# Will this change to a Trainium2 kernel pass its check?

The kernel runs 3 model parts in a row (pythia, phi, minicpm) on the 8 cores of one Trainium2 chip. It is written with Tile and Bass and kept as a source tree under src/, which a build step joins into one file. The check builds it, runs it in the instruction-level simulator with the race detector on, and compares the outputs with a reference. The source before the change passes.

## The change

~~~diff
--- a/src/main.py
+++ b/src/main.py
@@ -13,8 +13,8 @@
     "pythia.third phi.turn0 phi.stats1",
     "phi.totals pythia.fifth",
     "phi.turn1 phi.qkv0 pythia.sixth minicpm.meet",
-    "phi.qkv1",
-    "phi.up phi.up_more pythia.end",
+    "phi.qkv1 pythia.end",
+    "phi.up phi.up_more",
     "minicpm.hand minicpm.fetch phi.down0",
     "minicpm.more pythia.store_last minicpm.ready phi.out0 minicpm.squares phi.down1",
     "minicpm.gate minicpm.start minicpm.rms phi.sum0 minicpm.project phi.root0",
--- a/src/pythia/down.py
+++ b/src/pythia/down.py
@@ -68,8 +68,11 @@
 def mine(k, i):
     return k.mine[i][:] if i < HANDED else k.rows_of[i].mine
 def sum_tile(k, i):
-    add_up = split_sum if i < HANDED else pair_sum
-    add_up(k, mine(k, i), received(k, i), k.two[:], k.xcols[:, i], k.bias[:])
+    operands = mine(k, i), received(k, i), k.two[:], k.xcols[:, i], k.bias[:]
+    if i < HANDED:
+        split_sum(k, *operands)
+    else:
+        pair_sum(k, *operands, letter="p")
 def leave(k, i, **last):
     rows, flow = k.rows_of[i], k.xch.flow()
     if i < HANDED:
~~~

## Review

The diff moves pythia.end one step earlier in src/main.py and gives pair_sum a letter "p" in sum_tile of src/pythia/down.py. This look reads around the second hunk: which functions does sum_tile call, and with which operands?

~~~text
$ cat -n src/pythia/down.py | sed -n '1,80p'
1	from src.common import pipeline
2	from src.common.base import CORES, OWN, P, PARTS, chunk_columns
3	from src.common.exchange import GatheredRows, Rows, hand_on
4	from src.common.order import hold
5	from src.common.partials import scatter
6	from src.common.pe import accumulate
7	from src.common.reduce import bias_sum, pair_sum, split_sum
8	from src.common.routes import pe_arms
9	from src.pythia.attention import owns_rest
10	from src.pythia.config import DOWN, HANDED, NF, NT, OW, SECTIONS
11	def down_matmuls(k, acc, i, c):
12	    ts = slice(i * P, (i + 1) * P)
13	    columns = lambda rows: chunk_columns(rows, c)
14	    hid = lambda f: (k.hid[f][:, ts], columns(DOWN.of(k.wdn, f)))
15	    accumulate(k, acc, [(k.mixT[:, j, ts], columns(k.wo[j][:])) for j in range(2)], last=False)
16	    accumulate(k, acc, [hid(f) for f in range(NF - 1)], first=False, last=False)
17	    for rank in pe_arms(k.nc):
18	        if owns_rest(rank, i):
19	            accumulate(k, acc, [(k.mixR[:, ts], columns(k.wo[2][:]))], first=False, last=False)
20	    return accumulate(k, acc, [hid(NF - 1)], first=False)
21	def project(k, section):
22	    first, to = SECTIONS[section]
23	    tiles = [k.bank("down", [P, CORES, OW], at=[section, n]) for n in range(2)]
24	    out = []
25	    for n, m in enumerate(range(first, to)):
26	        (i, c), acc = divmod(m, PARTS), tiles[n % 2][:]
27	        part = k.part[i % 2]
28	        products = lambda acc=acc, i=i, c=c: down_matmuls(k, acc, i, c)
29	        finished = [part] if c == PARTS - 1 or m == to - 1 else []
30	        finished += [tiles[n % 2]] if n + 2 >= to - first else []
31	        out.append((products, acc, part[:, :, c, :], finished))
32	    pipeline.run_rounding(k, f"down{section}", out, 2, whole=[*k.wdn, *k.wo, k.mixT, k.mixR, *k.hid])
33	def project_last(k):
34	    first, to = SECTIONS[-1]
35	    chunks = [(k.bank("down", [P, CORES, OW], at=[len(SECTIONS) - 1, n]), m % PARTS) for n, m in enumerate(range(first, to))]
36	    i, done, full, hands = first // PARTS, {}, 0, k.hands
37	    tokens, part = slice(i * P, (i + 1) * P), k.part[i % 2]
38	    def products(features, weights, start=False, stop=False):
39	        return [k.pe.matmul(acc[:], features, chunk_columns(weights, c), start=start, stop=stop) for acc, c in chunks]
40	    with k.tc.tile_critical(name="down_last", done=done):
41	        steps = [(k.mixT[:, j, tokens], k.wo[j][:]) for j in range(2)]
42	        steps += [(k.hid[f][:, tokens], DOWN.of(k.wdn, f)) for f in range(NF)]
43	        free = {0: k.wo[0], 1: k.wo[1]} | {b + 1: k.wdn[n] for n, (_, b) in enumerate(DOWN.cuts)}
44	        for n, (features, weights) in enumerate(steps[:-1]):
45	            *_, last = products(features, weights, start=n == 0)
46	            if n in free:
47	                last.then_inc(hands.full, 1)
48	                full += 1
49	                done[hands.full, full] = [free[n]]
50	        for rank in pe_arms(k.nc):
51	            if owns_rest(rank, i):
52	                products(k.mixR[:, tokens], k.wo[2][:])
53	        for inst in products(*steps[-1], stop=True):
54	            inst.then_inc(hands.full, 1)
55	        for n, (acc, c) in enumerate(chunks):
56	            k.act.wait_ge(hands.full, full + n + 1)
57	            k.copy("a", part[:, :, c, :], acc[:]).then_inc(hands.free, 1)
58	        done[hands.full, full + len(chunks)] = [k.wo[2], k.wdn[len(DOWN) - 1], k.mixT, k.mixR, *k.hid]
59	        done[hands.free, len(chunks)] = [*(acc for acc, _ in chunks), part]
60	def received(k, i):
61	    return k.recv[i % 2][:]
62	def send(k, i, settle=True):
63	    scatter(k, k.xch.flow(), received(k, i), k.part[i % 2])
64	    if i >= HANDED:
65	        hold(k.tc, k.xch.triggers[-1].ins, k.heir.seen[i % 2], "the buffer is free everywhere")
66	    if settle:
67	        k.xch.settle_broadcasts()
68	def mine(k, i):
69	    return k.mine[i][:] if i < HANDED else k.rows_of[i].mine
70	def sum_tile(k, i):
71	    add_up = split_sum if i < HANDED else pair_sum
72	    add_up(k, mine(k, i), received(k, i), k.two[:], k.xcols[:, i], k.bias[:])
73	def leave(k, i, **last):
74	    rows, flow = k.rows_of[i], k.xch.flow()
75	    if i < HANDED:
76	        hand_on(k, flow, rows.whole, mine(k, i))
77	        store(k, i)
78	    else:
79	        rows.keep(k.pool)
80	        k.xch.to_root([(flow, rows.pieces(0, OWN))], [(flow, [rows.whole])], **last)
~~~

The look showed sum_tile calling split_sum for i below HANDED and pair_sum otherwise; the listing stops at line 80 and shows no caller, and the bodies come from src/common/reduce.py (import at line 7). What does the letter argument of pair_sum select?

~~~text
$ cat -n src/common/reduce.py | sed -n '1,70p'
1	from src.common.base import CORES
2	def pair_sum(k, out, parts, two, *more, letter="v"):
3	    k.xch.reader(k.add(letter, two, parts[:, 0:2, :], parts[:, 2:4, :]))
4	    for r in range(4, CORES, 2):
5	        k.add(letter, two, two, parts[:, r : r + 2, :])
6	    total = two[:, 0, :]
7	    k.add(letter, total, total, two[:, 1, :])
8	    for addend in more[:-1]:
9	        k.add(letter, total, total, addend)
10	    k.add(letter, out, total, more[-1])
11	def split_sum(k, out, parts, two, *more):
12	    at = out.shape[-1] * 5 // 8
13	    for letter, cols in (("v", slice(0, at)), ("p", slice(at, None))):
14	        more_of = [addend[:, cols] for addend in more]
15	        pair_sum(k, out[:, cols], parts[:, :, cols], two[:, :, cols], *more_of, letter=letter)
16	def pe_sum(k, acc, parts, group=True, start=False):
17	    n = parts.shape[1]
18	    for r in range(n):
19	        close = dict(start=False, stop=r == n - 1) if group else dict(start=start and r == 0)
20	        k.xch.reader((k.pe.matmul if group else k.mm)(acc, k.ident[:], parts[:, r, :], **close))
21	def bias_sum(k, out, biases):
22	    k.add("p", out, biases[:, 0, :], biases[:, 1, :])
~~~

The line 7 import of src/pythia/down.py names pair_sum, split_sum and bias_sum. This look follows sum_tile and the functions around it: where are sum_tile, leave, project_last, pair_sum and the step named end called or defined in src/?

~~~text
$ grep -rnE 'sum_tile|down\.leave|\bleave\(|project_last|pair_sum|split_sum|def end\b|pythia\.end|"end"|down\.send' src
src/main.py:17:    "phi.up phi.up_more pythia.end",
src/pythia/down.py:7:from src.common.reduce import bias_sum, pair_sum, split_sum
src/pythia/down.py:33:def project_last(k):
src/pythia/down.py:70:def sum_tile(k, i):
src/pythia/down.py:71:    add_up = split_sum if i < HANDED else pair_sum
src/pythia/down.py:73:def leave(k, i, **last):
src/pythia/down.py:90:    sum_tile(k, 0)
src/pythia/down.py:91:    leave(k, 0)
src/pythia/down.py:94:    sum_tile(k, 1)
src/pythia/down.py:95:    leave(k, 1)
src/pythia/down.py:100:    project_last(k)
src/pythia/down.py:103:    sum_tile(k, 2)
src/pythia/down.py:104:    leave(k, 2)
src/pythia/down.py:105:def end(k):
src/pythia/down.py:106:    sum_tile(k, 3)
src/pythia/down.py:107:    leave(k, 3, last=True)
src/pythia/layer.py:14:    STAGES |= {"fifth": fifth, "sixth": sixth, "end": end, "store_last": store_last}
src/pythia/plan.py:45:    **{f"own{n}": held([P, OWN], "end" if n else "sixth end") for n in range(NT - HANDED)},
src/common/reduce.py:2:def pair_sum(k, out, parts, two, *more, letter="v"):
src/common/reduce.py:11:def split_sum(k, out, parts, two, *more):
src/common/reduce.py:15:        pair_sum(k, out[:, cols], parts[:, :, cols], two[:, :, cols], *more_of, letter=letter)
src/phi/layer.py:71:    STAGES |= {"sum0": sum0, "root0": lambda k: to_root(k, 0), "send": send, "end": end, "closed": lambda k: None}
src/phi/out.py:4:from src.common.reduce import pair_sum, pe_sum, split_sum
src/phi/out.py:19:    split_sum(k, xs, k.recv[0:n], k.two[0:n], k.total[0:n, 0, :])
src/phi/out.py:24:    pair_sum(k, k.rows_of[0].mine, k.recv[:], k.two[:], k.total[:, 0, :], letter="p")
src/phi/out.py:28:def end(k):
~~~

The letter picks the engine given to k.add, and the first add passes through k.xch.reader (src/common/reduce.py:2-10). The grep put end at src/pythia/down.py:105. How do the steps from line 76 on order sums, sends and flows?

~~~text
$ cat -n src/pythia/down.py | sed -n '73,125p'
73	def leave(k, i, **last):
74	    rows, flow = k.rows_of[i], k.xch.flow()
75	    if i < HANDED:
76	        hand_on(k, flow, rows.whole, mine(k, i))
77	        store(k, i)
78	    else:
79	        rows.keep(k.pool)
80	        k.xch.to_root([(flow, rows.pieces(0, OWN))], [(flow, [rows.whole])], **last)
81	def store(k, i):
82	    k.rows_of[i].store(k.xch, k.sp, k.out[i * P : (i + 1) * P, :])
83	def down(k):
84	    project(k, 0)
85	    k.rows_of = [*(Rows(x[:]) for x in k.heir.x), *(GatheredRows(k, k.own, n) for n in range(NT - HANDED))]
86	    shared = [recv[:] for recv in k.recv] + [rows.whole for rows in k.rows_of]
87	    k.xch.open(shared, 2 * NT, counted=NT, own_barrier=True)
88	    bias_sum(k, k.bias[:], k.bias16[:])
89	    send(k, 0)
90	    sum_tile(k, 0)
91	    leave(k, 0)
92	    send(k, 1)
93	def second(k):
94	    sum_tile(k, 1)
95	    leave(k, 1)
96	def third(k):
97	    project(k, 1)
98	    send(k, 2)
99	def fifth(k):
100	    project_last(k)
101	    send(k, 3, settle=False)
102	def sixth(k):
103	    sum_tile(k, 2)
104	    leave(k, 2)
105	def end(k):
106	    sum_tile(k, 3)
107	    leave(k, 3, last=True)
108	    k.xch.close()
109	    store(k, 2)
110	def store_last(k):
111	    store(k, 3)
~~~

The same grep put own{n} at src/pythia/plan.py:45 with lifetimes written as step names, so moving end moves lifetimes. What other memory is placed by the end step there?

~~~text
$ cat -n src/pythia/plan.py | sed -n '1,75p'
1	from src.common.arena import held
2	from src.common.base import CORES, D, F32, KD, OWN, P, PARTS
3	from src.pythia.config import DOWN, FQ, FU, HANDED, HC, HD, NF, NT, OW, QKV, ROT, SPLIT, T, UP
4	TILES = {
5	    "bqkv": held([P, 3, HC, HD], "head up"),
6	    "bup16": held([NF, P], "head two"),
7	    "bup": held([P, NF], "two rest", F32),
8	    "ga": held([P, KD, 2], "head two", F32),
9	    "gm16": held([P, 2, KD], "head"),
10	    "gm": held([P, 2, KD], "head two", F32),
11	    "trig": held([P, ROT, 2, NT], "head", F32),
12	    "cos2": held([P, NT, 2, ROT], "head up", F32),
13	    "sin2": held([P, NT, 2, ROT], "head up", F32),
14	    **{f"x{i}": held([P, D], "head") for i in range(NT)},
15	    "xn": held([P, D], "head two", bufs=2),
16	    "junk": held([P, SPLIT], "head"),
17	    "triples": held([P, 3 * 2 * D // 512], "head", F32, bufs=4),
18	    "acc": held([P, 2], "head", F32, bufs=4),
19	    "mv": held([P, 2], "head", F32, bufs=4),
20	    "rstd": held([P, 1], "head", F32, bufs=4),
21	    "haT": held([P, KD, T], "head two"),
22	    "hmT": held([P, KD, T], "head rest"),
23	    **QKV.tiles("wqkv", lambda n: [P, 3, n, FQ], "head two"),
24	    "rot": held([P, 2 * HC, 2 * ROT], "two up", F32, bufs=2),
25	    "qk": held([P, 2 * HC, HD], "two up", bufs=2),
26	    "turn_a": held([P, 2 * HC, 2 * ROT], "two up", F32, bufs=2),
27	    "turn_b": held([P, 2 * HC, 2 * ROT], "two up", F32, bufs=2),
28	    "qkT": held([P, 2 * HC, T], "head up"),
29	    "v": held([P, NT, HC, HD + 1], "head up"),
30	    "masked": held([P, T], "two up", F32, bufs=2),
31	    "nmax": held([P, 1], "two up", F32, bufs=4),
32	    "probs": held([P, T], "two up", bufs=2),
33	    "probsT": held([P, NT, P], "two up", bufs=2),
34	    "rinv": held([P, HC, 1], "two up", F32, bufs=4),
35	    "mix": held([P, 2, 3 * P], "head up"),
36	    "mixT": held([P, 2, T], "two fifth"),
37	    "mixR": held([P, T], "two fifth"),
38	    **UP.tiles("wup", lambda n: [P, n, FU], "head rest"),
39	    **{f"hid{f}": held([P, T], "up fifth") for f in range(NF)},
40	    **DOWN.tiles("wdn", lambda n: [P, n, D], "up fifth"),
41	    **{f"wo{j}": held([P, D], "up fifth") for j in range(3)},
42	    **{f"part{n}": held([P, CORES, PARTS, OW], "down end" if n else "down third") for n in range(2)},
43	    **{f"recv{n}": held([P, CORES, OWN], "down end" if n else "down sixth") for n in range(2)},
44	    **{f"mine{i}": held([P, OWN], "down fifth") for i in range(HANDED)},
45	    **{f"own{n}": held([P, OWN], "end" if n else "sixth end") for n in range(NT - HANDED)},
46	    "bias16": held([P, 2, OWN], "rest down"),
47	    "bias": held([P, OWN], "down end", F32),
48	    "xcols": held([P, NT, OWN], "rest end"),
49	    "two": held([P, 2, OWN], "down end", F32),
50	}
51	BANKS = {
52	    "warm": 3,
53	    "gains": 6,
54	    "rotary": 2,
55	    "qkv": ((0, 1), (2, 3), (4, 5), (0, 1)),
56	    "turn": {
57	        (0, 0): 4, (0, 2): 5, (0, 5): 6, (1, 0): 7, (1, 2): 4, (1, 5): 5, (0, 8): 6, (0, 12): 7, (0, 16): 4,
58	        (2, 0): 5, (2, 8): 6, (2, 16): 7, (3, 0): 6, (3, 16): 7, (3, 8): 6,
59	    },
60	    "heads": (0, 1, 5, 6),
61	    "scores": 2,
62	    "probs": 3,
63	    "values": 7,
64	    "mix": 6,
65	    "up_bias": 5,
66	    "up": (4, 5, 0, 1),
67	    "down": ((0, 1), (2, 3), (0, 1, 6)),
68	}
~~~

The grep over src/ found the plan string in src/main.py:17. What do the steps around it say about the order of pythia.end against phi.qkv1 and phi.up?

~~~text
$ cat -n src/main.py | sed -n '1,75p'
1	from src.common.program import run, shards_of
2	from src.minicpm.layer import MiniCPM
3	from src.phi.layer import Phi
4	from src.pythia.layer import Pythia
5	LAYERS = (Pythia, Phi, MiniCPM)
6	TIMELINE = (
7	    "pythia.head",
8	    "pythia.two",
9	    "pythia.up",
10	    "pythia.rest phi.fetch",
11	    "phi.hand pythia.down",
12	    "phi.stats0 pythia.second",
13	    "pythia.third phi.turn0 phi.stats1",
14	    "phi.totals pythia.fifth",
15	    "phi.turn1 phi.qkv0 pythia.sixth minicpm.meet",
16	    "phi.qkv1",
17	    "phi.up phi.up_more pythia.end",
18	    "minicpm.hand minicpm.fetch phi.down0",
19	    "minicpm.more pythia.store_last minicpm.ready phi.out0 minicpm.squares phi.down1",
20	    "minicpm.gate minicpm.start minicpm.rms phi.sum0 minicpm.project phi.root0",
21	    "minicpm.keys",
22	    "minicpm.att0 phi.send",
23	    "phi.store0 minicpm.att1",
24	    "minicpm.att2",
25	    "minicpm.values phi.end minicpm.mix phi.store1",
26	    "minicpm.ffn phi.closed",
27	)
28	def input_shard_spec():
29	    return shards_of(LAYERS)
30	def tile_stack_pythia_phi_minicpm_b_kernel(tc, ins, outs):
31	    run(tc, LAYERS, TIMELINE, ins, outs)
~~~

In src/main.py:14-18, pythia.end now follows phi.qkv1 instead of phi.up_more. Seven names in src/pythia/plan.py:42-49 live until end, and own1 lives in end alone. pythia.end also closes the exchange and stores rows 2. How does src/common/exchange.py order the receive, the sends to the root and the close?

~~~text
$ cat -n src/common/exchange.py | sed -n '1,80p'
1	from contextlib import contextmanager
2	from concourse import bass
3	from src.common.base import BF16, CORES, D, ENG, GROUPS, P
4	from src.common.order import free_of
5	from src.common.routes import arms
6	class Flow:
7	    def __init__(self, slot):
8	        self.slot = slot
9	        self.broadcast = 0
10	        self.pieces = 0
11	class Exchange:
12	    def __init__(self, tc, arena):
13	        self.tc, self.nc, self.arena, self.cc, self.ranks, self.triggers = tc, tc.nc, arena, None, {}, []
14	    def open(self, shared, flows, counted=1, own_barrier=False):
15	        self.collective = self.tc.collective(
16	            replica_groups=GROUPS, shared_outs=shared, sems=flows + counted, alternate_barrier_sems=own_barrier
17	        )
18	        self.cc = self.collective.__enter__()
19	        self.slots = list(self.cc.sems)
20	        self.spare = [self.slots.pop() for _ in range(counted)]
21	        self.sent = self.spare.pop() if counted else None
22	        self.triggers, self.sources, self.told, self.counted = [], [], 0, 0
23	    def close(self):
24	        assert not self.slots, "flows of the block that nothing uses"
25	        for view in self.sources:
26	            self.arena.check_view(view)
27	        self.collective.__exit__(None, None, None)
28	    @contextmanager
29	    def block(self, shared, flows, **kind):
30	        self.open(shared, flows, **kind)
31	        yield self
32	        self.close()
33	    def flow(self):
34	        return Flow(self.slots.pop(0))
35	    def _broadcast(self, flow, there, here, **word):
36	        flow.broadcast += self.cc.remote_dma_broadcast_einops(
37	            there, here, remote_sem=flow.slot, local_sem=self.sent, **word
38	        )
39	        self.triggers.append(self.cc.last_trigger)
40	        self.sources.append(here)
41	        self.counted += 1
42	    def scatter(self, flow, there, here, word, **sizes):
43	        self._broadcast(flow, there, here, rearrange=word, sizes=sizes)
44	    def gather(self, flow, there, here, word, **sizes):
45	        self._broadcast(flow, there, here, repeat=word, sizes=sizes)
46	    def arrive(self, flow, *buffers):
47	        self.cc.wait_inc(flow.slot, flow.broadcast, acquire=list(buffers))
48	    def reader(self, inst):
49	        return free_of(self.tc, inst, self.triggers, "the arrivals cover the data")
50	    def _send(self, flow, there, here, arm, target):
51	        self.cc.remote_dma(
52	            there, here, remote_sem=flow.slot, local_sem=self.sent, pid=arm.chip[target].pnc,
53	            routing_id=arm.chip[target].rid, dma_engine_mask=arm.mask(arm.rank, target),
54	        )
55	    def swap(self, flow, there, here, shared):
56	        for arm in arms(self.tc, ENG.Pool):
57	            other = arm.rank ^ 1
58	            self._send(flow, there(arm.rank), here(arm.rank), arm, other)
59	            self.cc.wait_inc(flow.slot, arm.engines(other, arm.rank), acquire=[shared])
60	    def to_root(self, sends, arrived=(), last=False):
61	        self.sources += [here for _, pieces in sends for _, here in pieces(0)]
62	        for arm in arms(self.tc, ENG.Pool):
63	            for flow, pieces in sends if arm.rank else ():
64	                for there, here in pieces(arm.rank):
65	                    self._send(flow, there, here, arm, 0)
66	            if arm.rank == 0:
67	                for flow, buffers in arrived:
68	                    pieces = flow.pieces + sum(len(to(0)) for of, to in sends if of is flow)
69	                    self.cc.wait_inc(flow.slot, pieces * arm.arrivals(), acquire=buffers)
70	            if last:
71	                told = self.told + sum(len(to(0)) for _, to in sends)
72	                self._settle(told * arm.engines(arm.rank, 0) if arm.rank else 0)
73	        for flow, pieces in sends:
74	            flow.pieces += len(pieces(0))
75	            self.told += len(pieces(0))
76	    def all_to_root(self, flow, pieces, masks, arrived):
77	        self.sources += [here for _, here in pieces(0)]
78	        union = 0
79	        for mask in masks:
80	            union |= mask
~~~

The plan uses held from src/common/arena.py (src/pythia/plan.py:1). How does that file place a tile held for step names, and does a tile's address depend on the order of TIMELINE?

~~~text
$ cat -n src/common/arena.py | sed -n '1,80p'
1	from itertools import count, takewhile
2	from typing import NamedTuple
3	from src.common.base import BF16, F32, P
4	from src.common.packing import pack
5	SBUF_BYTES = 207 * 1024
6	BANK_BYTES = 2048
7	ALIGN = 32
8	WIDTH = {BF16: 2, F32: 4}
9	class Held(NamedTuple):
10	    shape: tuple
11	    first: str
12	    last: str
13	    dtype: object
14	    bufs: int
15	    follows: str | None
16	    @property
17	    def bytes(self):
18	        n = WIDTH[self.dtype]
19	        for width in self.shape[1:]:
20	            n *= width
21	        return -(-n // ALIGN) * ALIGN * self.bufs
22	def held(shape, life, dtype=BF16, bufs=1, follows=None):
23	    stages = life.split()
24	    return Held(tuple(shape), stages[0], stages[-1], dtype, bufs, follows)
25	def followers(plans):
26	    tiles = ((owner, name, tile) for owner, (tiles, _) in plans.items() for name, tile in tiles.items())
27	    return {(owner, name): tuple(tile.follows.split(".")) for owner, name, tile in tiles if tile.follows}
28	def lives(plans, timeline):
29	    steps = {stage: n for n, stages in enumerate(timeline) for stage in stages.split()}
30	    staged = {stage.split(".")[0] for stage in steps}
31	    out = {}
32	    for owner, (tiles, _) in plans.items():
33	        for name, tile in tiles.items():
34	            ends = (0, len(timeline))
35	            if owner in staged:
36	                ends = steps[f"{owner}.{tile.first}"], steps[f"{owner}.{tile.last}"]
37	            assert ends[0] <= ends[1], f"{owner}.{name} ends before it begins"
38	            out[owner, name] = (tile.bytes, *ends)
39	    return out
40	def every_second(plans):
41	    return [*plans][2::2]
42	class Arena:
43	    def __init__(self, ctx, tc, plans, timeline):
44	        self.plans, self.timeline, self.step, self.keys = plans, timeline, 0, {}
45	        self.lives = lives(plans, timeline)
46	        self.at = pack(self.lives, SBUF_BYTES, followers(plans), every_second(plans))
47	        self.sbuf = ctx.enter_context(tc.sbuf_pool(name="arena", bufs=1))
48	        self.psum = ctx.enter_context(tc.psum_pool(name="banks", bufs=1))
49	    def check(self, owner, name):
50	        _, first, last = self.lives[owner, name]
51	        assert first <= self.step <= last, f"{owner}.{name} is used in '{self.timeline[self.step]}', outside its life"
52	    def check_view(self, view):
53	        self.check(*self.keys[view.tensor.name])
54	    def tile(self, owner, name):
55	        held, label = self.plans[owner][0][name], f"{owner}_{name}"
56	        at = self.at[owner, name]
57	        tile = self.sbuf.tile(list(held.shape), held.dtype, name=label, tag=label, bufs=held.bufs, offset=at)
58	        self.keys[tile[:].tensor.name] = owner, name
59	        return tile
60	    def finish(self):
61	        unused = set(self.lives) - set(self.keys.values())
62	        assert not unused, f"tiles that nothing names: {sorted(unused)}"
63	    def bank_number(self, owner, purpose, at):
64	        n = self.plans[owner][1][purpose]
65	        for key in at if isinstance(at, list) else [] if at is None else [at]:
66	            n = n[key]
67	        return n
68	    def bank(self, owner, purpose, at, shape, dtype):
69	        n = self.bank_number(owner, purpose, at)
70	        return self.psum.tile(shape, dtype, name=f"{owner}_{purpose}_b{n}", offset=n * BANK_BYTES)
71	class Series:
72	    def __init__(self, scope, name, n):
73	        self.scope, self.name, self.n = scope, name, n
74	    def __len__(self):
75	        return self.n
76	    def __getitem__(self, i):
77	        if not 0 <= i < self.n:
78	            raise IndexError(f"{self.name}{i}")
79	        return getattr(self.scope, f"{self.name}{i}")
80	class Scope:
~~~

The arena places tiles by TIMELINE step (src/common/arena.py:28-46), so addresses may move. Exchange.reader drops the wait on triggers through free_of (lines 48-49) and last=True settles. Who in src/ defines or calls free_of, hold, heir, seen, GatheredRows, keep, settle_broadcasts, arrive and the blocks opened after end?

~~~text
$ grep -rnE 'def free_of|def hold|\bhold\(|\.seen\b|\bheir\b|class Rows|class GatheredRows|def keep|settle_broadcasts|\.arrive\(|xch\.(open|block)|\.meet|def meet|def _settle|own_barrier' src
src/main.py:15:    "phi.turn1 phi.qkv0 pythia.sixth minicpm.meet",
src/pythia/down.py:65:        hold(k.tc, k.xch.triggers[-1].ins, k.heir.seen[i % 2], "the buffer is free everywhere")
src/pythia/down.py:67:        k.xch.settle_broadcasts()
src/pythia/down.py:85:    k.rows_of = [*(Rows(x[:]) for x in k.heir.x), *(GatheredRows(k, k.own, n) for n in range(NT - HANDED))]
src/pythia/down.py:87:    k.xch.open(shared, 2 * NT, counted=NT, own_barrier=True)
src/pythia/attention.py:53:    with k.xch.block([k.mixR[:]], 1, counted=0, own_barrier=True) as xch:
src/common/partials.py:6:    k.xch.arrive(flow, recv[tokens])
src/common/stream.py:25:                hold(self.tc, self.tc.active_crit_inst, after, "stream gate")
src/common/order.py:2:def hold(tc, inst, after, reason):
src/common/order.py:5:def free_of(tc, inst, others, reason):
src/common/exchange.py:14:    def open(self, shared, flows, counted=1, own_barrier=False):
src/common/exchange.py:16:            replica_groups=GROUPS, shared_outs=shared, sems=flows + counted, alternate_barrier_sems=own_barrier
src/common/exchange.py:94:    def settle_broadcasts(self):
src/common/exchange.py:99:    def _settle(self, told):
src/common/exchange.py:111:    k.xch.arrive(flow, there)
src/common/exchange.py:116:    k.xch.arrive(flow, whole)
src/common/exchange.py:119:    k.xch.arrive(flow, x)
src/common/exchange.py:120:class Rows:
src/common/exchange.py:126:class GatheredRows(Rows):
src/common/exchange.py:135:    def keep(self, queue, there=None, here=None):
src/common/program.py:13:            one.heir, next_one.before = next_one, one
src/phi/down.py:29:    first = k.heir.x.shape[0]
src/phi/down.py:32:    k.xch.settle_broadcasts()
src/phi/norm.py:12:        k.seen.setdefault(tt, inst)
src/phi/layer.py:62:    arrivals = [rows.whole for rows in k.rows_of] + [t[:] for t in (k.recv, *k.heir.arrivals())]
src/phi/layer.py:63:    k.xch.open(arrivals, 3 + TT + 1 + k.heir.FLOWS, counted=2)
src/phi/layer.py:74:        self.qkv_acc, self.scores_of, self.seen = {}, {}, {}
src/phi/out.py:17:    xs = k.heir.xs[:]
src/phi/out.py:20:    hand_on(k, k.xch.flow(), k.heir.x[:], xs)
src/phi/out.py:27:    hold(k.tc, k.xch.triggers[-1].ins, k.heir.queries_read, "the buffer is free everywhere")
src/phi/out.py:29:    acc = k.heir.banks[k.bank_number("last_sum")][:, 0:NL]
src/minicpm/layer.py:14:def meet(k):
~~~

The grep listed _settle at src/common/exchange.py:99 and GatheredRows at 126; the phi exchange opens at src/phi/layer.py:63. Where do own1 and the root's whole lie, what does keep write, and what does the last settle wait for?

~~~text
$ cat -n src/common/exchange.py | sed -n '80,159p'
80	            union |= mask
81	        for arm in arms(self.tc, ENG.Pool):
82	            root = arm.chip[0]
83	            transfers = [
84	                bass.RemoteDMATransfer(
85	                    dma_engine_mask=mask, srcs=[bass.Src(here)],
86	                    dsts=[bass.Dst(there, rid=root.rid, pnc=root.pnc, write_sem=flow.slot.sem)],
87	                )
88	                for mask, (there, here) in zip(masks, pieces(arm.rank))
89	            ]
90	            self.cc.remote_dma_fused(transfers, local_sem=self.sent)
91	            if arm.rank == 0:
92	                self.cc.wait_inc(flow.slot, CORES * sum(mask.bit_count() for mask in masks), acquire=[arrived])
93	            self._settle((self.told * arm.engines(arm.rank, 0) if arm.rank else 0) + union.bit_count())
94	    def settle_broadcasts(self):
95	        assert not self.told
96	        count = self.counted * self.nc.gpsimd.remote_dma_broadcast_local_sem_inc
97	        self.cc.wait_inc(self.sent, count, acquire_for_writing=self.sources)
98	        self.sent, self.sources, self.counted = self.spare.pop(), [], 0
99	    def _settle(self, told):
100	        count = self.counted * self.nc.gpsimd.remote_dma_broadcast_local_sem_inc + told
101	        self.cc.wait_inc(self.sent, count, acquire_for_writing=self.sources, block_collective=True)
102	    def rank(self, queue):
103	        if queue not in self.ranks:
104	            self.ranks[queue] = queue.partition_id()
105	        return self.ranks[queue]
106	    def store(self, queue, out, here, row=None):
107	        queue.dma_start(out=out, in_=here, cond=self.rank(queue) == 0, max_dma_last_dim=row)
108	def all_to_all(k, there, here, word, **sizes):
109	    flow = k.xch.flow()
110	    k.xch.scatter(flow, there, here, word, **sizes)
111	    k.xch.arrive(flow, there)
112	def all_gather(k, whole, parts, word):
113	    flow = k.xch.flow()
114	    for there, here in parts:
115	        k.xch.gather(flow, there, here, word)
116	    k.xch.arrive(flow, whole)
117	def hand_on(k, flow, x, mine):
118	    k.xch.gather(flow, x.rearrange("p (r f) -> p r f", r=CORES), mine, "R p f -> S p R f")
119	    k.xch.arrive(flow, x)
120	class Rows:
121	    def __init__(self, whole):
122	        self.whole = whole
123	        self.slots = whole.rearrange("p (r f) -> p r f", r=CORES)
124	    def store(self, xch, queue, out):
125	        xch.store(queue, out, self.whole, row=2048)
126	class GatheredRows(Rows):
127	    def __init__(self, k, tiles, n):
128	        super().__init__(k.nc.dram_tensor(f"{k.NAME}_rows{n}", [P, D], BF16)[:, :])
129	        self.tiles, self.n = tiles, n
130	    @property
131	    def mine(self):
132	        return self.tiles[self.n][:]
133	    def pieces(self, a, b):
134	        return lambda rank: [(self.slots[:, rank, a:b], self.mine[:, a:b])]
135	    def keep(self, queue, there=None, here=None):
136	        there = self.slots[:, 0, 0 : self.mine.shape[-1]] if there is None else there
137	        queue.dma_start(out=there, in_=self.mine if here is None else here)
~~~

The grep named src/phi/layer.py:62-63 as the next exchange, with tiles of the heir among its arrivals. In which step does it open?

~~~text
$ cat -n src/phi/layer.py | sed -n '1,80p'
1	from src.common.exchange import GatheredRows
2	from src.common.layer import Layer
3	from src.common.stream import SHORT
4	from src.phi import config, plan
5	from src.phi.attention import scores, softmax, transpose_mix, transpose_p, transpose_qk, values
6	from src.phi.config import DOWN, DOWN_EARLY, E, NL, QKV, QKV_EARLY, TT, UP, UP_EARLY
7	from src.phi.down import down_by_row
8	from src.phi.loads import vectors, w_down, w_o, w_qkv, w_up
9	from src.phi.norm import small_vectors, stats0, stats1, totals, turn0, turn1
10	from src.phi.out import down1, end, out0, send, store, sum0, to_root
11	from src.phi.qkv import finish_qkv, qkv_steps
12	from src.phi.up import finish_up, up_steps
13	def fetch(k):
14	    k.stream.run("phi_first", [*vectors(k), *w_qkv(k, range(QKV_EARLY))])
15	def hand(k):
16	    k.stream.run("phi_more", [*w_qkv(k, range(QKV_EARLY, len(QKV))), *w_up(k, range(UP_EARLY))])
17	    small_vectors(k)
18	def qkv0(k):
19	    k.stream.run("phi_up", w_up(k, range(UP_EARLY, len(UP))), row=SHORT)
20	    qkv_steps(k, 0).rest()
21	def qkv1(k):
22	    k.stream.run("phi_down", w_down(k, range(DOWN_EARLY)))
23	    k.act.preload_act_table_set("natural_log_exp_and_others")
24	    for tt in range(TT):
25	        k.pool.memset(k.mix[tt][:, NL:], 0.0)
26	        k.pool.memset(k.v[:, tt, :, E : E + 1], 1.0)
27	    products = qkv_steps(k, 1)
28	    finish_qkv(k, 0)
29	    products.take(6)
30	    transpose_qk(k, 0)
31	    products.take(4)
32	    scores(k, 0)
33	    softmax(k, 0)
34	    products.take(8)
35	    transpose_p(k, 0)
36	    products.rest()
37	def up(k):
38	    k.stream.run("phi_out", [*w_down(k, range(DOWN_EARLY, len(DOWN))), *w_o(k)])
39	    k.up_todo = products = up_steps(k, 18)
40	    finish_qkv(k, 1)
41	    products.take(1)
42	    values(k, 0)
43	    products.take(2)
44	    transpose_qk(k, 1)
45	    transpose_mix(k, 0)
46	    products.take(2)
47	def up_more(k):
48	    products = k.up_todo
49	    scores(k, 1)
50	    softmax(k, 1)
51	    k.act.preload_act_table_set("gelu_apprx_tanh_and_others")
52	    products.take(4)
53	    transpose_p(k, 1)
54	    products.take(2)
55	    values(k, 1)
56	    products.take(2)
57	    transpose_mix(k, 1)
58	    products.rest()
59	    finish_up(k, 18)
60	def down0(k):
61	    k.rows_of = [GatheredRows(k, k.own, tt) for tt in range(TT)]
62	    arrivals = [rows.whole for rows in k.rows_of] + [t[:] for t in (k.recv, *k.heir.arrivals())]
63	    k.xch.open(arrivals, 3 + TT + 1 + k.heir.FLOWS, counted=2)
64	    down_by_row(k, 8)
65	class Phi(Layer):
66	    NAME = "phi"
67	    TILES, BANKS, SHARDS, WARM = plan.TILES, plan.BANKS, config.SHARDS, config.WARM
68	    STAGES = {"fetch": fetch, "hand": hand, "stats0": stats0, "turn0": turn0, "stats1": stats1, "turn1": turn1}
69	    STAGES |= {"totals": totals}
70	    STAGES |= {"qkv0": qkv0, "qkv1": qkv1, "up": up, "up_more": up_more, "down0": down0, "out0": out0, "down1": down1}
71	    STAGES |= {"sum0": sum0, "root0": lambda k: to_root(k, 0), "send": send, "end": end, "closed": lambda k: None}
72	    STAGES |= {"store0": lambda k: store(k, 0), "store1": lambda k: store(k, 1)}
73	    def start(self):
74	        self.qkv_acc, self.scores_of, self.seen = {}, {}, {}
~~~

The gathered rows lie in DRAM; in the exchange own1 in SBUF is only a source, and the last settle covers it before close. The phi exchange opens in down0. Those lines did not show which phi tiles begin near up. Open: placement. src/common/arena.py:4 imports pack: how does it place tiles, and can moving own1 into phi.qkv1's step or ending others earlier make it fail?

~~~text
$ cat -n src/common/packing.py | sed -n '1,80p'
1	from random import Random
2	SEEDS, TRIALS = 10, 500
3	SLACK = 4096
4	ORDERS = (
5	    lambda t: (t[1], -t[2], -t[0]),
6	    lambda t: (-t[2], t[1], -t[0]),
7	    lambda t: (t[1] - t[2], -t[0]),
8	)
9	def place(tiles, order, capacity):
10	    busy = [[] for _ in range(1 + max(last for _, _, last, _ in tiles))]
11	    at = [0] * len(tiles)
12	    for n in order:
13	        size, first, last, top = tiles[n]
14	        low, high = 0, None
15	        for start, end in sorted(set().union(*busy[first : last + 1])):
16	            if min(start, capacity) - low >= size:
17	                if not top:
18	                    break
19	                high = min(start, capacity) - size
20	            low = max(low, end)
21	        else:
22	            if top and capacity - low >= size:
23	                high = capacity - size
24	        at[n] = low if high is None else high
25	        for taken in busy[first : last + 1]:
26	            taken.append((at[n], at[n] + size))
27	    return at
28	def clash(tiles, at):
29	    keys = sorted(range(len(tiles)), key=lambda n: at[n])
30	    for n, a in enumerate(keys):
31	        for b in keys[n + 1 :]:
32	            if at[b] >= at[a] + tiles[a][0]:
33	                break
34	            if tiles[a][1] <= tiles[b][2] and tiles[b][1] <= tiles[a][2]:
35	                return a, b
36	def improved(order, tiles, high, random):
37	    order, tiles = list(order), list(tiles)
38	    for tile in random.sample(high, min(len(high), 2)):
39	        n = order.index(tile)
40	        order.insert(random.randint(max(0, n - 60), max(0, n - 1)), order.pop(n))
41	    if random.random() < 0.5:
42	        a, b = random.randrange(len(order)), random.randrange(len(order))
43	        order[a], order[b] = order[b], order[a]
44	    if random.random() < 0.3:
45	        n = random.choice(high) if random.random() < 0.3 else random.randrange(len(tiles))
46	        tiles[n] = (*tiles[n][:3], not tiles[n][3])
47	    return order, tiles
48	def chained(named, follows):
49	    heads = {}
50	    for key in named:
51	        head = key
52	        while head in follows:
53	            assert named[follows[head]][2] < named[head][1], f"{head} begins before {follows[head]} ends"
54	            head = follows[head]
55	        heads[key] = head
56	    merged = {}
57	    for key, head in heads.items():
58	        size, first, last = named[key]
59	        before = merged.get(head, (size, first, last))
60	        merged[head] = max(size, before[0]), min(first, before[1]), max(last, before[2])
61	    return merged, heads
62	def pack(named, capacity, follows, tops=()):
63	    merged, heads = chained(named, follows)
64	    at = search({key: (*tile, key[0] in tops) for key, tile in merged.items()}, capacity)
65	    return {key: at[head] for key, head in heads.items()}
66	def search(named, capacity):
67	    for seed in range(1, SEEDS + 1):
68	        over, at = lowered(list(named.values()), capacity, Random(seed))
69	        if not over:
70	            return dict(zip(named, at))
71	    raise AssertionError(f"{over} bytes too many, of tiles that reach beyond {capacity}")
72	def lowered(tiles, capacity, random):
73	    beyond = lambda at: [max(0, at[n] + tiles[n][0] - capacity) for n in range(len(tiles))]
74	    orders = [sorted(range(len(tiles)), key=lambda n: rank(tiles[n])) for rank in ORDERS]
75	    over, order = min((sum(beyond(place(tiles, order, capacity))), order) for order in orders)
76	    at, best = place(tiles, order, capacity), over
77	    for trial in range(TRIALS):
78	        high = [n for n, b in enumerate(beyond(at)) if b]
79	        if not high:
80	            break
~~~

The look showed that place seeks separate bytes for tiles whose lives share a step, that chained asserts that followers begin later, and that search looks for a fit. It did not show whether the new lives fit. The placement hazard stays open in bytes. Does the changed kernel pass?

## Verdict

1. pythia.end moves from after phi.up_more to after phi.qkv1, one step earlier. pair_sum for i at or above HANDED uses letter "p" instead of the default "v" (src/common/reduce.py:2-10).
2. recv1 read: reader removes dependencies on the triggers because the arrivals cover the data (src/common/exchange.py:48-49). scatter still has arrive acquire recv (src/common/partials.py:6, exchange.py:46-47). split_sum already uses reader with "p" (reduce.py:13-15), though a precedent alone is no proof; how free_of treats the engine was not read, so a small risk remains.
3. Reuse of recv1 and part1: send 3 keeps its hold on heir.seen (src/pythia/down.py:65). The final to_root with last=True settles sources before close (exchange.py:70-72, 99-101). Counts and flow order do not change, since send 3 and root sends keep their order (down.py:99-108).
4. own1: remote pieces land in DRAM rows, so in the exchange own1 is only a source in SBUF (exchange.py:126-137). No peer's piece is sent into own1.
5. Blocking: end waits for send 3, issued in fifth, and for root pieces, issued in sixth and in end; the phi exchange opens later, in down0 (src/phi/layer.py:60-63). No cycle was seen.
6. Weightiest, open: packing. own1 now lives at phi.qkv1's step, and the other end tiles, already live there, end one step sooner (src/pythia/plan.py:42-49). Placement honours lives (src/common/packing.py:9-27), but the search may miss a fit. A fit is likely.

Forecast: passes.

## The check

~~~text
tile_stack_pythia_phi_minicpm_b.py: 48 modules, 2649 lines
Relative error of output 0 in the simulator: 3.905e-03
Relative error of output 1 in the simulator: 5.740e-03
Relative error of output 2 in the simulator: 7.356e-03
1 passed
~~~

## What the pass rests on

The check passed, so the lives fit. Left open was how the Pool add reads recv1 once reader has dropped its dependence on the triggers. Does the arrive in src/common/partials.py:6, found by the earlier grep, cover the buffer that this add reads?

~~~text
$ cat -n src/common/partials.py | sed -n '1,20p'
1	from src.common.base import P
2	def flat(tile):
3	    return tile[:].rearrange("p r c n -> p r (c n)")
4	def scatter(k, flow, recv, partial, tokens=slice(0, P)):
5	    k.xch.scatter(flow, recv[tokens], flat(partial)[tokens], "R p S n -> S p R n")
6	    k.xch.arrive(flow, recv[tokens])
~~~

src/common/exchange.py:4 takes free_of from src/common/order.py, where the earlier grep showed it at line 5 and hold at line 2. Does free_of depend on the engine of the instruction, now Pool in sum_tile?

~~~text
$ cat -n src/common/order.py | sed -n '1,20p'
1	from concourse import mybir
2	def hold(tc, inst, after, reason):
3	    sync = mybir.DependencyInfo(mybir.DependencyClass.Sync, mybir.DependencyReason.DATA)
4	    tc.add_manual_dep(inst, after.ins.name, sync, reason=reason)
5	def free_of(tc, inst, others, reason):
6	    for other in others:
7	        tc.declare_no_dep(inst.ins, other.ins, reason=reason)
8	    return inst
~~~

Exchange.arrive rests on cc.wait_inc with acquire (src/common/exchange.py:46-47), and _settle on block_collective (line 101). Where in lib/concourse/tile.py are wait_inc and these arguments defined?

~~~text
$ grep -rnE 'def wait_inc|block_collective|acquire_for_writing' lib/concourse/tile.py
(library or docs, not printed)
~~~

scatter acquires recv in arrive, and free_of declares no dependence regardless of engine. The grep in lib/concourse/tile.py pointed to wait_inc at 727. What else can hold the Pool add if the acquired list lacks recv1?

~~~text
$ cat -n lib/concourse/tile.py | sed -n '727,806p'
(library or docs, not printed)
~~~

The docstring of wait_inc says that, where acquire names a buffer that the peers wrote, whatever this core later reads or writes in it waits for the arrivals. It also says that the marker itself executes nothing if the wait is not for a kept semaphore and block_collective is not set. So the acquire of recv1 is what orders the Pool add behind the peers. If send 3 keeps its flow and count but names part1 in place of recv1, what does the check report?

The arrive in src/common/partials.py:6 acquires recv1, so the first Pool add of sum_tile(k, 3) waits for the peers' pieces. Exchange.reader has declared that add free of the triggers (src/common/exchange.py:48-49), and the marker executes nothing itself. The patch keeps the scatter, flow slot and announced count of send 3, but acquires k.part[1] in its place. The Pool add then has no wait for the last broadcast, and may read recv1 while peers still write it.

~~~diff
--- a/src/pythia/down.py
+++ b/src/pythia/down.py
@@ -60,7 +60,12 @@
 def received(k, i):
     return k.recv[i % 2][:]
 def send(k, i, settle=True):
-    scatter(k, k.xch.flow(), received(k, i), k.part[i % 2])
+    if i < 3:
+        scatter(k, k.xch.flow(), received(k, i), k.part[i % 2])
+    else:
+        flow = k.xch.flow()
+        k.xch.scatter(flow, received(k, i), k.part[i % 2][:].rearrange("p r c n -> p r (c n)"), "R p S n -> S p R n")
+        k.xch.arrive(flow, k.part[i % 2][:])
     if i >= HANDED:
         hold(k.tc, k.xch.triggers[-1].ins, k.heir.seen[i % 2], "the buffer is free everywhere")
     if settle:
~~~

Data race: the race detector should report RaceCondition on pythia's recv1, between a broadcast write issued by core 0 and the first Pool add of sum_tile(k, 3).

~~~text
tile_stack_pythia_phi_minicpm_b.py: 48 modules, 2654 lines
E   concourse.bass_interp.WorkerRaceCondition: Worker process crashed during simulation: 1 (exit code 1), 2 (exit code 1), 3 (exit code 1), 4 (exit code 1), 5 (exit code 1), 6 (exit code 1), 8 (exit code 1)
E   Worker 1 raised bass_rust.RaceCondition: Multi-core race on pythia_recv1_3903: prior op issued by core 0, current op issued by core 0 (detected on core 0)
E   READ(pythia_recv1_3903) without proper synchronization with prior op WRITE(pythia_recv1_3903) that updates collective_6_88 to 10, but this READ only waited on collective_6_88 >= 0.
E   Prior Instruction I-5873 :  PL RemoteDMABroadcastHostgenTriggerAnt wait:S[bank_free]>=27 out=[dt.bfloat16@pythia_recv1_3903_set:[[2560, 128], [1, 2560]]] in=[dt.bfloat16@pythia_part1_1798_set:[[2560, 128], [1, 2560]]] contiguous_bytes=640 remote_sem=123 remote_sem_name=collective_6_88 local_sem_update=SyncUpdate(sync_type='semaphore', id=117, ant_name='collective_0_88', update_mode='sem-add-imm', update_value=16, update_reg=None) src_stride_d=640 src_stride_i=262144 src_stride_j=0 dst_stride_s=640 dst_stride_i=262144 dst_stride_j=0 dim_i=128 dim_j=1 dst_shared=False cce=0 cce_dtype=0 replica_group_size=8 port_peer_only=False  layer=timed_kernel
E   Current Instruction I-6240 :  PL TensorTensor out=[dt.float32@pythia_two_3912_set:[[640, 128], [1, 640]]] in=[dt.bfloat16@pythia_recv1_3903_set:[[2560, 128], [1, 640]], dt.bfloat16@pythia_recv1_3903_set+640:[[2560, 128], [1, 640]]] op=AluOpType.add  update:S[Pool_88]++1 layer=timed_kernel
E   Prior WRITE AP: PhysicalAccessPattern(ap=[[2560, 128], [1, 320]], offset=0, dtype=dt.bfloat16, dynamic_ap_info=None, memref='pythia_recv1_3903', memsetref='pythia_recv1_3903_set', shape_register=None, bass_ap=None)
E   Current READ AP: PhysicalAccessPattern(ap=[[2560, 128], [1, 640]], offset=0, dtype=dt.bfloat16, dynamic_ap_info=None, memref='pythia_recv1_3903', memsetref='pythia_recv1_3903_set', shape_register=None, bass_ap=None)
E   Shadow view of prior WRITE:1348
E   Shadow view of current READ:1547
E   Prior Instruction Traceback:
E     File "test_sim_stack_pythia_phi_minicpm_b.py", line 1161, in test_tile_stack_pythia_phi_minicpm_b
E       _rtest()
E     File "test_sim_stack_pythia_phi_minicpm_b.py", line 867, in test_tile_stack_pythia_phi_minicpm_b
E       _ret = tile_stack_pythia_phi_minicpm_b_kernel(tc, ins, outs)
E     File "src/main.py:31, in tile_stack_pythia_phi_minicpm_b_kernel
E       common_program__run(tc, LAYERS, TIMELINE, ins, outs)
E     File "src/common/program.py:29, in common_program__run
E       common_program__Program(ctx, tc, layers, timeline, ins, outs).run()
E     File "src/common/program.py:21, in run
E       by_name[owner].STAGES[name](by_name[owner])
E     File "src/pythia/down.py:109, in pythia_down__fifth
E       pythia_down__send(k, 3, settle=False)
E     File "src/pythia/down.py:67, in pythia_down__send
E       k.xch.scatter(flow, pythia_down__received(k, i), k.part[i % 2][:].rearrange("p r c n -> p r (c n)"), "R p S n -> S p R n")
E     File "src/common/exchange.py:43, in scatter
E       self._broadcast(flow, there, here, rearrange=word, sizes=sizes)
E     File "src/common/exchange.py:36, in _broadcast
E       flow.broadcast += self.cc.remote_dma_broadcast_einops(
E     File "concourse/tile.py", line 989, in remote_dma_broadcast_einops
E     File "concourse/bass.py", line 830, in remote_dma_broadcast_einops
E   Current Instruction Traceback:
E     File "test_sim_stack_pythia_phi_minicpm_b.py", line 1161, in test_tile_stack_pythia_phi_minicpm_b
E       _rtest()
E     File "test_sim_stack_pythia_phi_minicpm_b.py", line 867, in test_tile_stack_pythia_phi_minicpm_b
E       _ret = tile_stack_pythia_phi_minicpm_b_kernel(tc, ins, outs)
E     File "src/main.py:31, in tile_stack_pythia_phi_minicpm_b_kernel
E       common_program__run(tc, LAYERS, TIMELINE, ins, outs)
E     File "src/common/program.py:29, in common_program__run
...
E     File "src/common/layer.py:37, in add
E       return self.engine(letter).tensor_tensor(out=out, in0=in0, in1=in1, op=common_base__ALU.add)
E   caused by RuntimeError: in instruction I-6240: OpDebugInfo(OpDebugInfoData { op_name: None, tensorizer_id: None, filename: Some("tile_stack_pythia_phi_minicpm_b.py"), lineno: Some(572), bass_funcname: Some("common_layer__Layer.add"), kernel_name: Some("test_tile_stack_pythia_phi_minicpm_b:timed_kernel"), 
E   (The other workers' errors are in this exception's `raised`, and on stderr.)
1 failed
~~~

## Why

The changed kernel passed with the sum of tile 3 in letter "p". Exchange.reader frees its first add from the triggers, while the arrive in src/common/partials.py:6 names recv1 in its acquire, with no engine in the call. With part1 named instead for send 3, the race detector raised RaceCondition on worker 1: the Pool TensorTensor I-6240 read pythia_recv1 having waited only for collective_6_88 >= 0, while the prior broadcast I-5873, also issued by core 0, updates it to 10. The runs do not isolate the earlier place of pythia.end, the final settle or the packing; the pass shows only that they held together with the new engine. In these runs, the first add of tile 3 held where arrive named the buffer it reads, and raced where arrive kept flow and count but named another buffer.

Read before the verdict: src/pythia/down.py:1-80, src/common/reduce.py:1-70, src/pythia/down.py:73-125, src/pythia/plan.py:1-75, src/main.py:1-75, src/common/exchange.py:1-80, src/common/arena.py:1-80, src/common/exchange.py:80-159, src/phi/layer.py:1-80, src/common/packing.py:1-80.
